# Will this change to a Trainium2 kernel pass its check?

The kernel runs 3 model parts in a row (electra, cnx2, lstm) on the 8 cores of one Trainium2 chip. It is written with Tile and Bass and kept as a source tree under src/, which a build step joins into one file. The check builds it, runs it in the instruction-level simulator with the race detector on, and compares the outputs with a reference. The source before the change passes.

## The change

~~~diff
--- a/src/cnx2/conv.py
+++ b/src/cnx2/conv.py
@@ -39,7 +39,7 @@
     t = blocks(k, 2, n, OWN, P, "nT")
     for c in range(CT):
         scale_shift(k, hT[:, c, :], t[:, c, :], COLS[b].col(k, "g", c), COLS[b].col(k, "b", c), act=c % 3 == 2)
-def run(k, b):
+def run(k, b, port):
     norm(k, b, conv(k, b))
-    k.exchange.gather(k.sb(f"c{b}_hTa")[:], k.sb(f"c{b}_hT")[:], "R p t c -> S p R t c")
+    port.gather(k.sb(f"c{b}_hT")[:], "R p t c -> S p R t c")
 
--- a/src/cnx2/down.py
+++ b/src/cnx2/down.py
@@ -2,7 +2,7 @@
 from src.common.types import ACT, ALU, CORES, F32, P
 from src.cnx2.config import CT, FM, HALO, OWN, T
 from src.cnx2.plan import COLS
-def run(k, b):
+def run(k, b, port):
     nc, w, hid, ys = k.nc, k.sb(f"c{b}_wdown"), k.sb(f"c{b}_hid"), k.sb(f"c{b}_ys")
     lo = HALO if b == 0 else 0
     for t in range(CT):
@@ -15,9 +15,11 @@
             nc.vector.tensor_scalar_mul(out, in_, ls)
     if lo:
         hi = lo + OWN
-        nc.gpsimd.memset(ys[:, 0, :, :lo], 0.0)
-        nc.gpsimd.memset(ys[:, CORES - 1, :, hi:], 0.0)
         nc.vector.tensor_copy(ys[:, 1:, :, :lo], ys[:, :-1, :, hi - lo : hi])
         nc.vector.tensor_copy(ys[:, :-1, :, hi:], ys[:, 1:, :, lo : 2 * lo])
-    k.exchange.scatter(k.sb(f"c{b}_yr")[:], ys[:].rearrange("p s t c -> p s (t c)"), "R p S c -> S p R c")
+    port.scatter(ys[:].rearrange("p s t c -> p s (t c)"), "R p S c -> S p R c")
+def prepare(k):
+    ys = k.sb("c0_ys")
+    k.nc.gpsimd.memset(ys[:, 0, :, :HALO], 0.0)
+    k.nc.gpsimd.memset(ys[:, CORES - 1, :, HALO + OWN :], 0.0)
 
--- a/src/cnx2/grn.py
+++ b/src/cnx2/grn.py
@@ -2,23 +2,24 @@
 from src.common.types import ALU, AXIS, CORES, F32, P
 from src.cnx2.config import EPS, FF, FM
 from src.cnx2.plan import COLS
-def run(k, b):
+def run(k, b, port):
     nc, g = k.nc, k.sb(f"c{b}_grn")
-    size, factor, small = g[:, 1, :], g[:, 2, :], g[:, 3, :]
-    one, sums, ones = k.sb(f"c{b}_sum1"), k.sb(f"c{b}_sums"), k.sb("ones_f")
+    size, one, ones = g[:, 1, :], k.sb(f"c{b}_sum1"), k.sb("ones_f")
     ps = k.ps(6, [P, 1], F32, "size")
     for m in range(FM):
         nc.gpsimd.tensor_tensor(size[:, m : m + 1], g[:, 0, m : m + 1], k.sb("half")[:], ALU.pow)
         group(k, ps[:1, :], [(ones[:, :1], size[:, m : m + 1])], start=m == 0, stop=m == FM - 1)
     nc.vector.tensor_scalar_add(one[:], ps[:1, :], EPS * FF / CORES)
-    k.exchange.gather(sums[:], one[:], "R o c -> S o R c")
+    port.gather(one[:], "R o c -> S o R c")
+def scale(k, b):
+    nc, g, hid, sums, ones = k.nc, k.sb(f"c{b}_grn"), k.sb(f"c{b}_hid"), k.sb(f"c{b}_sums"), k.sb("ones_f")
+    size, factor, small = g[:, 1, :], g[:, 2, :], g[:, 3, :]
     nc.vector.scalar_tensor_tensor(factor, size, float(FF), COLS[b].cols(k, "grn"), ALU.mult, ALU.mult)
     tot = k.ps(7, [P, CORES], F32, "sizes")
     group(k, tot[:, :], [(ones[:1, :], sums[:].rearrange("o r c -> o (r c)"))])
     nc.vector.reduce_sum(small[:, 0:1], tot[:, :], AXIS.X)
     nc.vector.reciprocal(small[:, 1:2], small[:, 0:1])
     nc.vector.tensor_scalar(factor, factor, small[:, 1:2], 1.0, ALU.mult, ALU.add)
-    hid = k.sb(f"c{b}_hid")
     for m in range(FM):
         nc.vector.tensor_scalar_mul(hid[:, m, :], hid[:, m, :], factor[:, m : m + 1])
 
--- a/src/cnx2/output.py
+++ b/src/cnx2/output.py
@@ -6,9 +6,10 @@
     for t in range(CT):
         k.nc.tensor.transpose(ps[:OWN, t * P : (t + 1) * P], k.sb("c_yT")[:, t, :], k.sb("ident")[:, :])
     copy(k, k.sb("c_rows")[:, :], ps[:OWN, :], act=True)
+def clear(k):
+    k.nc.gpsimd.memset(k.sb("c_y")[:], 0.0)
 def send(k):
     y, own = k.sb("c_y"), k.sb("c_rows")
-    k.nc.gpsimd.memset(y[:], 0.0)
     k.nc.gpsimd.tensor_copy(y[:, 0, :], own[:])
     k.exchange.to_rank0(lambda r: y[:] if r is None else y[:, r, :], own[:])
     k.nc.sync.dma_start(out=k.outs[1][:, :].rearrange("(r p) n -> p r n", p=OWN), in_=y[:])
--- a/src/cnx2/plan.py
+++ b/src/cnx2/plan.py
@@ -20,14 +20,14 @@
         Span(c + "res", (P, CT, cols), F32, "e_out" if b == 0 else "c0_sum", c + "sum"),
         Span(c + "n", (OWN, D), BF16, c + "conv", c + "conv"),
         Span(c + "hT", (P, CT, OWN), BF16, c + "conv", c + "up"),
-        Span(c + "hTa", (P, CORES, CT, OWN), BF16, c + "conv", c + "up"),
+        Span(c + "hTa", (P, CORES, CT, OWN), BF16, "e_ffn" if b == 0 else "c0_down", c + "up"),
         Span(c + "hid", (P, FM, T), BF16, c + "up", c + "down"),
         Span(c + "sq", (P, T), BF16, c + "up", c + "up"),
         Span(c + "grn", (P, 4, FM), F32, c + "up", c + "down"),
         Span(c + "sum1", (1, 1), F32, c + "up", c + "down"),
-        Span(c + "sums", (1, CORES, 1), F32, c + "up", c + "down"),
-        Span(c + "ys", (P, CORES, CT, cols), BF16, c + "up", c + "sum"),
-        Span(c + "yr", (P, CORES, CT * cols), BF16, c + "up", c + "sum"),
+        Span(c + "sums", (1, CORES, 1), F32, c + "conv", c + "down"),
+        Span(c + "ys", (P, CORES, CT, cols), BF16, c + "conv", c + "sum"),
+        Span(c + "yr", (P, CORES, CT * cols), BF16, c + "conv", c + "sum"),
         Span(c + "st", (OWN, 2, 6), F32, c + "conv", c + "conv"),
         Span(c + "mv", (OWN, 4), F32, c + "conv", c + "conv"),
         *COLS[b].spans,
@@ -36,7 +36,7 @@
     Span("c_mask", (P, WIDE), F32, "begin", "c0_sum"),
     Span("c_yT", (P, CT, OWN), BF16, "c1_sum", "l_recur"),
     Span("c_rows", (OWN, D), BF16, "l_begin", "l_recur"),
-    Span("c_y", (OWN, CORES, D), BF16, "l_begin", "l_recur"),
+    Span("c_y", (OWN, CORES, D), BF16, "c1_up", "l_recur"),
     *block_spans(0),
     *block_spans(1),
 ]
--- a/src/common/arena.py
+++ b/src/common/arena.py
@@ -1,6 +1,6 @@
 from dataclasses import dataclass
 import concourse.bass as bass
-from src.common.stages import ORDER
+from src.common.stages import ORDER, STAGES
 from src.common.types import BANK, size_of
 ALIGN = 64
 LIMIT = 207 * 1024
@@ -40,10 +40,14 @@
         assert self.top <= LIMIT, f"the plan needs {self.top} bytes of {LIMIT}"
         self.sbuf = stack.enter_context(tc.tile_pool(name="arena", bufs=1))
         self.psum = stack.enter_context(tc.tile_pool(name="banks", bufs=1, space=bass.MemoryType.PSUM))
-        self.tiles, self.count = {}, 0
+        self.tiles, self.count, self.now = {}, 0, 0
+    def stage(self, name):
+        assert ORDER[name] >= self.now, name
+        self.now = ORDER[name]
     def __call__(self, name):
+        s = self.spans[name]
+        assert ORDER[s.born] <= self.now <= ORDER[s.dies], f"{name} is not in use in stage {STAGES[self.now]}"
         if name not in self.tiles:
-            s = self.spans[name]
             self.tiles[name] = self.sbuf.tile(list(s.shape), s.dtype, name=name, offset=self.at[name])
         return self.tiles[name]
     def bank(self, first, shape, dtype, name):
--- a/src/common/exchange.py
+++ b/src/common/exchange.py
@@ -1,18 +1,25 @@
+from contextlib import contextmanager
 from concourse import mybir
 from concourse.replica_groups import get_cc_xor_peer_info
 from src.common.types import CORES, GROUP
 ARMS = 256
+class Port:
+    def __init__(self, c, dst):
+        self.c, self.dst = c, dst
+    def gather(self, src, pattern, **sizes):
+        self._send(src, repeat=pattern, sizes=sizes or None)
+    def scatter(self, src, pattern, **sizes):
+        self._send(src, rearrange=pattern, sizes=sizes or None)
+    def _send(self, src, **word):
+        inc = self.c.remote_dma_broadcast_einops(self.dst, src, remote_sem=self.c.sems[0], **word)
+        self.c.wait_inc(self.c.sems[0], inc, acquire=[self.dst])
 class Exchange:
     def __init__(self, k):
         self.k = k
-    def gather(self, dst, src, pattern, stream=None, **sizes):
-        self._one(dst, src, stream, repeat=pattern, sizes=sizes or None)
-    def scatter(self, dst, src, pattern, stream=None, **sizes):
-        self._one(dst, src, stream, rearrange=pattern, sizes=sizes or None)
-    def _one(self, dst, src, stream, **word):
+    @contextmanager
+    def open(self, dst, stream=None):
         with self.k.tc.collective(replica_groups=GROUP, shared_outs=[dst], sems=1, stream=stream) as c:
-            inc = c.remote_dma_broadcast_einops(dst, src, remote_sem=c.sems[0], **word)
-            c.wait_inc(c.sems[0], inc, acquire=[dst])
+            yield Port(c, dst)
     def to_rank0(self, dst, src, stream="out"):
         whole = dst(None)
         with self.k.tc.collective(replica_groups=GROUP, shared_outs=[whole], sems=1, stream=stream) as c:
--- a/src/common/kernel.py
+++ b/src/common/kernel.py
@@ -9,6 +9,8 @@
         self.exchange = Exchange(self)
         self.pid = self.nc.sync.partition_id()
         self.const = {}
+    def stage(self, name):
+        self.arena.stage(name)
     def sb(self, name):
         return self.arena(name)
     def ps(self, first, shape, dtype, name):
--- a/src/common/softmax.py
+++ b/src/common/softmax.py
@@ -1,12 +1,9 @@
 from src.common.types import ACT, ALU, AXIS
-def exponentials(k, s, n, p, small):
-    v = k.nc.vector
-    top, total, inv = small[:, 0:1], small[:, 1:2], small[:, 2:3]
-    v.tensor_reduce(top, s, AXIS.XY, ALU.max, negate=True)
-    out = p[:n, :].rearrange("q (h c) -> q h c", c=s.shape[-1])
-    k.nc.scalar.activation(out, s, ACT.Exp, bias=top, accum_out=total)
-    v.reciprocal(inv, total)
-def normalize(k, n, p, small, pool):
-    e = k.nc.gpsimd if pool else k.nc.vector
-    e.tensor_scalar_mul(p[:n, :], p[:n, :], small[:, 2:3])
+def exponentials(k, s, p, top):
+    k.nc.vector.tensor_reduce(top, s, AXIS.XY, ALU.max, negate=True)
+    k.nc.scalar.activation(p.rearrange("q (h c) -> q h c", c=s.shape[-1]), s, ACT.Exp, bias=top)
+def normalized(k, out, o, inverse):
+    n = o.shape[0] // 2
+    k.nc.vector.reciprocal(inverse, o[n:])
+    k.nc.vector.tensor_mul(out, o[:n], inverse)
 
--- a/src/electra/attention.py
+++ b/src/electra/attention.py
@@ -9,31 +9,33 @@
     q = k.sb("e_qT")[:, i * P : (i + 1) * P]
     for h in range(2):
         group(k, s[:, h, :HALF], [(q, k.sb("e_kT")[:, h * HALF : (h + 1) * HALF])])
-    p, small = k.sb(f"e_p{i}"), k.sb("e_soft")[:, i, :]
-    softmax.exponentials(k, s[:, :, :HALF], P, p, small)
-    softmax.normalize(k, P, p, small, pool=i < NT - 1)
-def mix(k, i):
+    softmax.exponentials(k, s[:, :, :HALF], k.sb(f"e_p{i}")[:, :], k.sb("e_top")[:, i : i + 1])
+def turn(k, i):
     p, pT = k.sb(f"e_p{i}"), k.sb(f"e_pT{i % 2}")
     t = k.ps(4 + i % 2, [P, NT, P], BF16, "pT")
     for c in range(NT):
         k.nc.tensor.transpose(t[:, c, :], p[:, c * P : (c + 1) * P], k.sb("ident")[:, :])
-    copy(k, pT[:], t[:], act=i % 2)
-    o = k.ps(6 + i % 2, [E, P], F32, "o")
+    copy(k, pT[:], t[:], act=True)
+def mix(k, i):
+    o, pT = k.ps(6 + i % 2, [P, P], F32, "o"), k.sb(f"e_pT{i % 2}")
     group(k, o[:], [(k.sb("e_v")[:, c, :], pT[:, c, :]) for c in range(NT)])
-    k.nc.scalar.copy(k.sb("e_oT")[:, i * P : (i + 1) * P], o[:])
+    softmax.normalized(k, k.sb("e_oT")[:, i * P : (i + 1) * P], o[:], k.sb(f"e_o{i % 2}")[:])
 def windows(k):
     m, o = k.sb("e_mix"), k.sb("e_oT")
-    k.nc.gpsimd.tensor_copy(m[:, :, :HEAD], o[:, :FIRST].rearrange("e (s c) -> e s c", c=HEAD))
+    k.nc.scalar.copy(m[:, :, :HEAD], o[:, :FIRST].rearrange("e (s c) -> e s c", c=HEAD))
     wide = o[:, FIRST - HALO : T - HALO].rearrange("e (s c) -> e s c", c=OWN)
     wide = bass.AP(wide.tensor, wide.offset, [*wide.ap[:-1], (1, WIDE)])
     k.nc.vector.tensor_copy(m[:, :, HEAD:], wide)
+def prepare(k):
+    k.nc.gpsimd.memset(k.sb("e_oT")[:, T:], 0.0)
+    k.nc.gpsimd.memset(k.sb("e_v")[:, :, E:], 1.0)
 def attend(k):
-    k.nc.gpsimd.memset(k.sb("e_oT")[:, T:], 0.0)
     scores(k, 0)
+    scores(k, 1)
     for i in range(NT):
-        if i + 1 < NT:
-            scores(k, i + 1)
+        turn(k, i)
+        if i + 2 < NT:
+            scores(k, i + 2)
         mix(k, i)
     windows(k)
-    k.exchange.scatter(k.sb("e_mixT")[:], k.sb("e_mix")[:], "R (p a) S c -> S (R p) a c", a=4)
 
--- a/src/electra/ffn.py
+++ b/src/electra/ffn.py
@@ -22,5 +22,7 @@
             up(k, m + LEAD)
         w = k.sb(f"e_wdown{m // PER}")[:, m % PER, :]
         group(k, y[:NR, :], [(k.sb("e_hid")[:, m, :], w)], start=False, stop=m == FT - 1)
+    return y
+def finish(k, y):
     norm_transposed(k, y, "g_m", "b_m", k.sb("e_yT"), 1)
 
--- a/src/electra/output.py
+++ b/src/electra/output.py
@@ -6,10 +6,11 @@
     for c in range(KT):
         k.nc.tensor.transpose(ps[:NR, c * P : (c + 1) * P], k.sb("e_yT")[:, c, :], k.sb("ident")[:, :])
     copy(k, k.sb("e_rows")[:, :], ps[:NR, :], act=True)
+def clear(k):
+    k.nc.gpsimd.memset(k.sb("e_y")[:], 0.0)
 def send(k):
     y, own = k.sb("e_y"), k.sb("e_rows")
     n = HEAD + HALO + OWN
-    k.nc.gpsimd.memset(y[:], 0.0)
     k.nc.gpsimd.tensor_copy(y[:n, 0, :], own[:n, :])
     k.exchange.to_rank0(lambda r: y[:n] if r is None else y[:n, r, :], own[:n, :])
     out = k.outs[0]
--- a/src/electra/plan.py
+++ b/src/electra/plan.py
@@ -13,11 +13,12 @@
     Span("e_brow", (1, 3 * E), BF16, "begin", "e_qkv"),
     Span("e_qT", (E, T), BF16, "e_qkv", "e_attn"),
     Span("e_kT", (E, T), BF16, "e_qkv", "e_attn"),
-    Span("e_v", (P, NT, E), BF16, "e_qkv", "e_attn"),
+    Span("e_v", (P, NT, 2 * E), BF16, "begin", "e_attn"),
     *[Span(f"e_p{i}", (P, T), BF16, "e_attn", "e_attn") for i in range(NT)],
     *[Span(f"e_pT{i}", (P, NT, P), BF16, "e_attn", "e_attn") for i in range(2)],
-    Span("e_soft", (P, NT, 4), F32, "e_attn", "e_attn"),
-    Span("e_oT", (E, T + HALO), BF16, "e_attn", "e_attn"),
+    *[Span(f"e_o{i}", (E, P), F32, "e_attn", "e_attn") for i in range(2)],
+    Span("e_top", (P, NT), F32, "e_attn", "e_attn"),
+    Span("e_oT", (E, T + HALO), BF16, "begin", "e_attn"),
     Span("e_mix", (E, CORES, NR), BF16, "e_attn", "e_proj"),
     Span("e_mixT", (P, KT, NR), BF16, "e_attn", "e_proj"),
     Span("e_res", (NR, D), BF16, "begin", "e_proj"),
@@ -31,8 +32,8 @@
     Span("e_st", (P, 1, 6), F32, "e_proj", "e_out"),
     Span("e_mv", (P, 4), F32, "e_proj", "e_out"),
     Span("e_yT", (P, KT, NR), BF16, "e_out", "c0_conv"),
-    Span("e_rows", (NR, D), BF16, "e_out", "c0_up"),
-    Span("e_y", (NR, CORES, D), BF16, "c0_up", "c0_sum"),
+    Span("e_rows", (NR, D), BF16, "e_out", "c0_sum"),
+    Span("e_y", (NR, CORES, D), BF16, "c0_conv", "c0_sum"),
     *COLS.spans,
 ]
 def specs(all8):
@@ -44,10 +45,10 @@
     i, load = k.ins, k.stream.load
     w = {c: i[f"electra_w_{c}"][:, :].rearrange("(t p) n -> p t n", p=P) for c in "qkv"}
     wqk, wv, brow = k.sb("e_wqk"), k.sb("e_wv"), k.sb("e_brow")
+    load(wqk, [(wqk[:, :, :E], w["q"]), (wqk[:, :, E:], w["k"])], queue="act")
     for t in range(NT):
         x = k.sb(f"e_x{t}")
-        load(x, [(x[:], i["electra_x"][t * P : (t + 1) * P, :])], queue="act" if t % 2 else "sp")
-    load(wqk, [(wqk[:, :, :E], w["q"]), (wqk[:, :, E:], w["k"])], queue="act")
+        load(x, [(x[:], i["electra_x"][t * P : (t + 1) * P, :])], queue="act" if t == 3 else "sp")
     load(wv, [(wv[:], w["v"])])
     row = lambda c: i[f"electra_b_{c}"][:].rearrange("(o n) -> o n", o=1)
     load(brow, [(brow[:, n * E : (n + 1) * E], row(c)) for n, c in enumerate("qkv")], queue="act")
--- a/src/electra/qkv.py
+++ b/src/electra/qkv.py
@@ -8,7 +8,7 @@
         ps, x = k.ps(t % 4, [P, KT, P], BF16, "xT"), k.sb(f"e_x{t}")
         for c in range(KT):
             k.nc.tensor.transpose(ps[:, c, :], x[:, c * P : (c + 1) * P], ident[:, :])
-        copy(k, xT[:, :, t * P : (t + 1) * P], ps[:, :, :], act=t % 2)
+        copy(k, xT[:, :, t * P : (t + 1) * P], ps[:, :, :], act=t == NT - 1)
 def project(k):
     nc, xT, w, row, ones = k.nc, k.sb("e_xT"), k.sb("e_wqk"), k.sb("e_brow"), k.sb("ones")
     qk = k.ps(4, [P, 2, BANK_F32], F32, "qk")
@@ -24,5 +24,5 @@
         r = slice(t * P, (t + 1) * P)
         pairs = [(xT[:, c, r], k.sb("e_wv")[:, c, :]) for c in range(KT)] + [(ones[:1, :P], row[:, 2 * E :])]
         group(k, v[:, t, :], pairs)
-    k.nc.scalar.copy(k.sb("e_v")[:], v[:])
+    k.nc.scalar.copy(k.sb("e_v")[:, :, :E], v[:])
 
--- a/src/lstm/begin.py
+++ b/src/lstm/begin.py
@@ -1,18 +1,16 @@
 from src.common.types import ALU, AXIS, BF16, CORES, P
 from src.lstm.config import B, CH, CT, HS, KR, POS, Q, ROWS
 G = 2
-def gather_input(k):
+def take_input(k):
     got, x = k.sb("l_xg"), k.sb("l_xT")
-    k.exchange.gather(got[:], k.sb("c_yT")[:], "R p t c -> S p R t c")
     x = x[:].rearrange("p t (r c) -> p r t c", c=POS)
     k.nc.vector.tensor_copy(x[:, 0], got[:, 0])
     for r in range(1, CORES):
         k.nc.gpsimd.tensor_copy(x[:, r], got[:, r])
-def double_gate(k):
-    for name in ("l_win", "l_wback", "l_bin"):
-        t = k.sb(name)
-        g = t[:, G, :] if name == "l_bin" else t[:, :, G, :]
-        k.nc.vector.tensor_scalar_mul(g, g, 2.0)
+def double_gate(k, name):
+    t = k.sb(name)
+    g = t[:, G, :] if name == "l_bin" else t[:, :, G, :]
+    k.nc.vector.tensor_scalar_mul(g, g, 2.0)
 def first_state(k):
     h0, ident = k.sb("l_h0"), k.sb("ident")
     ps = k.ps(6, [P, KR, B], BF16, "h0T")
--- a/src/lstm/mlp.py
+++ b/src/lstm/mlp.py
@@ -15,5 +15,6 @@
         ps = k.ps((7, 4, 5)[n], [P, 512], F32, "mdown")
         group(k, ps[:], [(hid[:, m, :], w[:, m, cols]) for m in range(FM)])
         copy(k, ys[:, cols], ps[:], act=n % 2)
-    k.exchange.scatter(k.sb(f"l{c}_yr")[:], ys[:], "R (S q) n -> S (R q) n", stream="rows", q=Q)
+    with k.exchange.open(k.sb(f"l{c}_yr")[:], stream="rows") as port:
+        port.scatter(ys[:], "R (S q) n -> S (R q) n", q=Q)
 
--- a/src/lstm/norm.py
+++ b/src/lstm/norm.py
@@ -13,5 +13,6 @@
     wide = lambda key: COLS.cols(k, key).unsqueeze(2).to_broadcast([P, HT, Q])
     v.tensor_mul(nT[:], t[:], wide("g_m"))
     v.tensor_add(nT[:], nT[:], wide("b_m"))
-    k.exchange.gather(k.sb(f"l{c}_nTa")[:], nT[:], "R p t c -> S p R t c", stream="rows")
+    with k.exchange.open(k.sb(f"l{c}_nTa")[:], stream="rows") as port:
+        port.gather(nT[:], "R p t c -> S p R t c")
 
--- a/src/lstm/plan.py
+++ b/src/lstm/plan.py
@@ -29,9 +29,9 @@
     Span("l_iota", (P, CT, HS), F32, "l_begin", "l_begin"),
     Span("l_sel", (P, CT, HS), BF16, "l_begin", "l_out"),
     Span("l_c", (P, CU), F32, "l_begin", "l_recur"),
-    Span("l_xg", (P, CORES, CT, POS), BF16, "c1_sum", "l_begin"),
+    Span("l_xg", (P, CORES, CT, POS), BF16, "c1_down", "l_begin"),
     Span("l_xT", (P, CT, T), BF16, "l_begin", "l_out"),
-    Span("l_h", (P, STEPS + 1, KR, B), BF16, "l_begin", "l_out"),
+    Span("l_h", (P, STEPS + 1, KR, B), BF16, "c1_sum", "l_out"),
     *[Span(f"l_s{i}", (P, GATES, CU), F32, "l_begin", "l_recur") for i in range(2)],
     *[Span(f"l_t{i}", (P, 3, CU), F32, "l_begin", "l_recur") for i in range(2)],
     *[Span(f"l_hb{i}", (P, CU), BF16, "l_begin", "l_recur") for i in range(2)],
@@ -40,7 +40,7 @@
     Span("l_brow", (1, HS + H), BF16, "c0_conv", "l_out"),
     Span("l_wmup", (P, HT, FS), BF16, "l_begin", "l_out"),
     Span("l_wmdown", (P, FM, H), BF16, "l_begin", "l_out"),
-    Span("l_pick", (ROWS, Q), BF16, "l_begin", "l_out"),
+    Span("l_pick", (ROWS, Q), BF16, "begin", "l_out"),
     Span("l_y", (ROWS, PARTS, H), BF16, "l_begin", "l_out"),
     *COLS.spans,
     *[s for c in range(PARTS) for s in part_spans(c)],
--- a/src/lstm/proj.py
+++ b/src/lstm/proj.py
@@ -13,5 +13,6 @@
         term(lambda t: h[:, c * PART + t + 1, r, :], w[:, r, :], stop=r == KR - 1)
     k.nc.vector.bn_stats(z[:, ZP:], ps[:])
     k.nc.scalar.copy(z[:, :ZP].bitcast(BF16), ps[:])
-    k.exchange.scatter(k.sb(f"l{c}_zr")[:], z[:], "R (S q) n -> S q R n", stream="rows", q=Q)
+    with k.exchange.open(k.sb(f"l{c}_zr")[:], stream="rows") as port:
+        port.scatter(z[:], "R (S q) n -> S q R n", q=Q)
 
--- a/src/lstm/recur.py
+++ b/src/lstm/recur.py
@@ -1,21 +1,22 @@
 from src.lstm.cell import turn, update
 from src.lstm.config import CH, CU, STEPS
 from src.lstm.gates import Gates
-AHEAD = 7
+AHEAD = 9
 def run(k, between):
     h = k.sb("l_h")
     now = Gates(k, 0)
     now.inputs()
     for step in range(STEPS):
-        now.state()
-        hb = update(k, step, now.ps)
-        now = Gates(k, step + 1) if step + 1 < STEPS else None
-        if now:
-            now.inputs(AHEAD)
-        hs = turn(k, step, hb)
         slot = h[:, step + 1].rearrange("p (a j) b -> p a (j b)", j=CH)
-        k.exchange.gather(slot, hs[:], "R (p a) c -> S (R p) a c", stream="state", a=CU // 16)
-        if now:
-            now.inputs()
+        with k.exchange.open(slot, stream="state") as port:
+            now.state()
+            hb = update(k, step, now.ps)
+            now = Gates(k, step + 1) if step + 1 < STEPS else None
+            if now:
+                now.inputs(AHEAD)
+            hs = turn(k, step, hb)
+            port.gather(hs[:], "R (p a) c -> S (R p) a c", a=CU // 16)
+            if now:
+                now.inputs()
         between(step)
 
--- a/src/schedule.py
+++ b/src/schedule.py
@@ -16,51 +16,86 @@
     e_plan.load_rest(k)
     c_plan.load_params(k, 1)
     c_plan.load(k)
+    attention.prepare(k)
     spin(k, 7, 7)
+    k.stage("e_qkv")
     qkv.transpose_x(k)
+    c_plan.COLS[0].build(k, 7)
     qkv.project(k)
     qkv.values(k)
-    c_plan.COLS[0].build(k, 7)
     e_plan.COLS.build(k, 7)
-    attention.attend(k)
+    k.stage("e_attn")
     taps.build(k, 0, k.nc.gpsimd)
+    with k.exchange.open(k.sb("e_mixT")[:]) as port:
+        attention.attend(k)
+        port.scatter(k.sb("e_mix")[:], "R (p a) S c -> S (R p) a c", a=4)
     k.nc.scalar.preload_act_table(ACT.Gelu_apprx_tanh)
+    k.stage("e_proj")
     ps = proj.open_sums(k)
     c_plan.COLS[1].build(k, 6)
     spin(k, 5, 9)
     proj.project(k, ps)
-    ffn.ffn(k)
+    k.stage("e_ffn")
+    y = ffn.ffn(k)
     taps.build(k, 1, k.nc.vector)
+    k.stage("e_out")
+    ffn.finish(k, y)
     conv.take(k)
+def block(k, b):
+    ex = k.exchange.open
+    with ex(k.sb(f"c{b}_hTa")[:]) as port:
+        k.stage(f"c{b}_conv")
+        if b == 0:
+            down.prepare(k)
+        conv.run(k, b, port)
+    if b == 0:
+        e_output.rows(k)
+        conv.residual(k)
+        l_plan.load_first(k)
+    spin(k, 7, 12)
+    with ex(k.sb(f"c{b}_sums")[:]) as port:
+        k.stage(f"c{b}_up")
+        up.run(k, b)
+        grn.run(k, b, port)
+    if b == 0:
+        e_output.clear(k)
+    else:
+        c_output.clear(k)
+    with ex(k.sb(f"c{b}_yr")[:]) as port:
+        k.stage(f"c{b}_down")
+        grn.scale(k, b)
+        down.run(k, b, port)
+    begin.double_gate(k, "l_wback" if b else "l_win")
+    spin(k, 7, 12)
 def cnx2(k):
-    l_plan.load_first(k)
-    for b in range(2):
-        conv.run(k, b)
-        if b == 0:
-            e_output.rows(k)
-            conv.residual(k)
-        spin(k, 7, 12)
-        up.run(k, b)
-        if b == 0:
-            e_output.send(k)
-        grn.run(k, b)
-        down.run(k, b)
-        spin(k, 7, 12)
-        total.first(k) if b == 0 else total.last(k)
-    begin.gather_input(k)
+    block(k, 0)
+    k.stage("c0_sum")
+    total.first(k)
+    e_output.send(k)
+    block(k, 1)
+    with k.exchange.open(k.sb("l_xg")[:]) as port:
+        k.stage("c1_sum")
+        total.last(k)
+        port.gather(k.sb("c_yT")[:], "R p t c -> S p R t c")
+def lstm(k):
+    k.stage("l_begin")
+    l_plan.load_rest(k)
     c_output.rows(k)
-def lstm(k):
-    l_plan.load_rest(k)
-    l_plan.COLS.build(k, 7)
-    begin.double_gate(k)
+    begin.double_gate(k, "l_bin")
     begin.first_state(k)
     begin.pick(k)
+    l_plan.COLS.build(k, 7)
+    spin(k, 6, 8)
+    begin.take_input(k)
     begin.select(k)
     l_output.clear(k)
+    k.stage("l_recur")
     recur.run(k, lambda step: tail.between(k, step, {1: [lambda: c_output.send(k)]}))
+    k.stage("l_out")
     tail.rest(k)
 def run(k):
-    with k.tc.manual_schedule(engines={mybir.EngineType.PE}):
+    e = mybir.EngineType
+    with k.tc.manual_schedule(engines={e.PE, e.Activation, e.DVE, e.Pool}):
         electra(k)
         cnx2(k)
         lstm(k)
~~~

## Review

The diff moves buffer births, adds stage tracking, opens collectives earlier, and puts four engines under manual scheduling. Which calls run in which order before the change, so that each stage mark in the diff can be set against them?

~~~text
$ cat -n src/schedule.py | sed -n '1,66p'
1	from concourse import mybir
2	from src.cnx2 import conv, down, grn, output as c_output, plan as c_plan, taps, total, up
3	from src.common import consts
4	from src.common.types import ACT, ALL
5	from src.common.warm import spin
6	from src.electra import attention, ffn, output as e_output, plan as e_plan, proj, qkv
7	from src.lstm import begin, output as l_output, plan as l_plan, recur, tail
8	def specs():
9	    return {**e_plan.specs(ALL), **c_plan.specs(ALL), **l_plan.specs(ALL)}
10	def spans():
11	    return [*consts.SPANS, *e_plan.SPANS, *c_plan.SPANS, *l_plan.SPANS]
12	def electra(k):
13	    e_plan.load_first(k)
14	    c_plan.load_params(k, 0, queue="act")
15	    consts.build(k)
16	    e_plan.load_rest(k)
17	    c_plan.load_params(k, 1)
18	    c_plan.load(k)
19	    spin(k, 7, 7)
20	    qkv.transpose_x(k)
21	    qkv.project(k)
22	    qkv.values(k)
23	    c_plan.COLS[0].build(k, 7)
24	    e_plan.COLS.build(k, 7)
25	    attention.attend(k)
26	    taps.build(k, 0, k.nc.gpsimd)
27	    k.nc.scalar.preload_act_table(ACT.Gelu_apprx_tanh)
28	    ps = proj.open_sums(k)
29	    c_plan.COLS[1].build(k, 6)
30	    spin(k, 5, 9)
31	    proj.project(k, ps)
32	    ffn.ffn(k)
33	    taps.build(k, 1, k.nc.vector)
34	    conv.take(k)
35	def cnx2(k):
36	    l_plan.load_first(k)
37	    for b in range(2):
38	        conv.run(k, b)
39	        if b == 0:
40	            e_output.rows(k)
41	            conv.residual(k)
42	        spin(k, 7, 12)
43	        up.run(k, b)
44	        if b == 0:
45	            e_output.send(k)
46	        grn.run(k, b)
47	        down.run(k, b)
48	        spin(k, 7, 12)
49	        total.first(k) if b == 0 else total.last(k)
50	    begin.gather_input(k)
51	    c_output.rows(k)
52	def lstm(k):
53	    l_plan.load_rest(k)
54	    l_plan.COLS.build(k, 7)
55	    begin.double_gate(k)
56	    begin.first_state(k)
57	    begin.pick(k)
58	    begin.select(k)
59	    l_output.clear(k)
60	    recur.run(k, lambda step: tail.between(k, step, {1: [lambda: c_output.send(k)]}))
61	    tail.rest(k)
62	def run(k):
63	    with k.tc.manual_schedule(engines={mybir.EngineType.PE}):
64	        electra(k)
65	        cnx2(k)
66	        lstm(k)
~~~

src/schedule.py sets the order. Where does src/common/arena.py place each span, and what makes two spans share bytes?

~~~text
$ cat -n src/common/arena.py | sed -n '1,51p'
1	from dataclasses import dataclass
2	import concourse.bass as bass
3	from src.common.stages import ORDER
4	from src.common.types import BANK, size_of
5	ALIGN = 64
6	LIMIT = 207 * 1024
7	@dataclass(frozen=True)
8	class Span:
9	    name: str
10	    shape: tuple
11	    dtype: object
12	    born: str
13	    dies: str
14	    @property
15	    def bytes(self):
16	        n = size_of(self.dtype)
17	        for d in self.shape[1:]:
18	            n *= d
19	        return -(-n // ALIGN) * ALIGN
20	    def meets(self, other):
21	        return ORDER[self.born] <= ORDER[other.dies] and ORDER[other.born] <= ORDER[self.dies]
22	def place(spans):
23	    placed, at = [], {}
24	    for s in sorted(spans, key=lambda s: (-s.bytes, ORDER[s.born], s.name)):
25	        assert s.name not in at, s.name
26	        taken = sorted((at[t.name], at[t.name] + t.bytes) for t in placed if s.meets(t))
27	        off = 0
28	        for lo, hi in taken:
29	            if off + s.bytes <= lo:
30	                break
31	            off = max(off, hi)
32	        at[s.name] = off
33	        placed.append(s)
34	    return at
35	class Arena:
36	    def __init__(self, tc, stack, spans):
37	        self.spans = {s.name: s for s in spans}
38	        self.at = place(spans)
39	        self.top = max(self.at[s.name] + s.bytes for s in spans)
40	        assert self.top <= LIMIT, f"the plan needs {self.top} bytes of {LIMIT}"
41	        self.sbuf = stack.enter_context(tc.tile_pool(name="arena", bufs=1))
42	        self.psum = stack.enter_context(tc.tile_pool(name="banks", bufs=1, space=bass.MemoryType.PSUM))
43	        self.tiles, self.count = {}, 0
44	    def __call__(self, name):
45	        if name not in self.tiles:
46	            s = self.spans[name]
47	            self.tiles[name] = self.sbuf.tile(list(s.shape), s.dtype, name=name, offset=self.at[name])
48	        return self.tiles[name]
49	    def bank(self, first, shape, dtype, name):
50	        self.count += 1
51	        return self.psum.tile(list(shape), dtype, name=f"{name}_{self.count}", offset=first * BANK)
~~~

src/common/arena.py lines 20 to 34 let spans share bytes where their stage ranges do not meet, and the diff adds asserts on ORDER, one of which names the stage by STAGES. Does src/common hold STAGES and ORDER as the diff needs?

~~~text
$ grep -rnE 'STAGES|ORDER|^    "|def |k\.|nc\.|tc\.|c\.' src/common
src/common/params.py:1:from src.common.arena import Span
src/common/params.py:2:from src.common.types import BF16, F32, P
src/common/params.py:4:    def __init__(self, name, sizes, born, built, dies):
src/common/params.py:15:    def load(self, k, sources, queue="sp"):
src/common/params.py:16:        raw = k.sb(f"{self.name}_raw")
src/common/params.py:18:        k.stream.load(raw, [(at(key), sources[key]) for key in self.sizes], queue)
src/common/params.py:19:    def build(self, k, bank):
src/common/params.py:20:        ps = k.ps(bank, [P, self.rows], BF16, f"{self.name}_t")
src/common/params.py:21:        raw, cols = k.sb(f"{self.name}_raw"), k.sb(f"{self.name}_cols")
src/common/params.py:22:        k.nc.tensor.transpose(ps[:, :], raw[:, :], k.sb("ident")[: self.rows, : self.rows])
src/common/params.py:23:        k.nc.vector.tensor_copy(cols[:, :], ps[:, :])
src/common/params.py:24:    def col(self, k, key, i=0):
src/common/params.py:26:        return k.sb(f"{self.name}_cols")[:, c : c + 1]
src/common/params.py:27:    def cols(self, k, key):
src/common/params.py:29:        return k.sb(f"{self.name}_cols")[:, c : c + self.sizes[key]]
src/common/stages.py:1:STAGES = (
src/common/stages.py:2:    "begin",
src/common/stages.py:3:    "e_qkv", "e_attn", "e_proj", "e_ffn", "e_out",
src/common/stages.py:4:    "c0_conv", "c0_up", "c0_down", "c0_sum",
src/common/stages.py:5:    "c1_conv", "c1_up", "c1_down", "c1_sum",
src/common/stages.py:6:    "l_begin", "l_recur", "l_proj", "l_norm", "l_mlp", "l_out",
src/common/stages.py:8:ORDER = {name: i for i, name in enumerate(STAGES)}
src/common/stages.py:9:LAST = STAGES[-1]
src/common/transpose.py:1:from src.common.types import BF16, P
src/common/transpose.py:2:def blocks(k, bank, src, rows, width, name):
src/common/transpose.py:3:    n = src.shape[-1] // width
src/common/transpose.py:4:    ps = k.ps(bank, [P, n, rows], BF16, name)
src/common/transpose.py:5:    ident = k.sb("ident")
src/common/transpose.py:7:        k.nc.tensor.transpose(ps[:width, i, :], src[:rows, i * width : (i + 1) * width], ident[:rows, :rows])
src/common/warm.py:1:from src.common.types import BANK_F32, F32, P
src/common/warm.py:2:def spin(k, bank, count, cols=BANK_F32):
src/common/warm.py:3:    z, ps = k.sb("zeros"), k.ps(bank, [P, BANK_F32], F32, "spin")
src/common/warm.py:5:        k.nc.tensor.matmul(ps[:, :cols], z[:, :P], z[:, :cols], start=i == 0, stop=i == count - 1)
src/common/arena.py:3:from src.common.stages import ORDER
src/common/arena.py:4:from src.common.types import BANK, size_of
src/common/arena.py:15:    def bytes(self):
src/common/arena.py:20:    def meets(self, other):
src/common/arena.py:21:        return ORDER[self.born] <= ORDER[other.dies] and ORDER[other.born] <= ORDER[self.dies]
src/common/arena.py:22:def place(spans):
src/common/arena.py:24:    for s in sorted(spans, key=lambda s: (-s.bytes, ORDER[s.born], s.name)):
(113 lines in all)
~~~

The common grep showed the 20 stages at src/common/stages.py lines 1 to 9. Which spans does src/cnx2/plan.py hold, and which loads does it issue in which function?

~~~text
$ cat -n src/cnx2/plan.py | sed -n '1,64p'
1	import concourse.bass as bass
2	import numpy as np
3	from src.common.arena import Span
4	from src.common.params import Columns
5	from src.common.types import BF16, CORES, F32, P
6	from src.cnx2.config import BLOCKS, CT, D, FM, FS, HALO, OWN, T, TAPS, WIDE
7	COLS = [
8	    Columns(f"c{b}", dict(taps=TAPS * CT, g=CT, b=CT, b_down=CT, ls=CT, b_up=FM, grn=FM), "begin", "e_proj", f"c{b}_sum")
9	    for b in range(BLOCKS)
10	]
11	def block_spans(b):
12	    c = f"c{b}_"
13	    cols = WIDE if b == 0 else OWN
14	    return [
15	        Span(c + "wup", (P, CT, FS), BF16, "begin", c + "up"),
16	        Span(c + "wdown", (P, FM, D), BF16, "begin", c + "down"),
17	        Span(c + "diag", (P, CT, TAPS, P), BF16, "begin", c + "conv"),
18	        Span(c + "bl", (P, CT), F32, "begin", c + "sum"),
19	        *([Span(c + "x", (P, CT, WIDE), BF16, "c0_sum", c + "conv")] if b else []),
20	        Span(c + "res", (P, CT, cols), F32, "e_out" if b == 0 else "c0_sum", c + "sum"),
21	        Span(c + "n", (OWN, D), BF16, c + "conv", c + "conv"),
22	        Span(c + "hT", (P, CT, OWN), BF16, c + "conv", c + "up"),
23	        Span(c + "hTa", (P, CORES, CT, OWN), BF16, c + "conv", c + "up"),
24	        Span(c + "hid", (P, FM, T), BF16, c + "up", c + "down"),
25	        Span(c + "sq", (P, T), BF16, c + "up", c + "up"),
26	        Span(c + "grn", (P, 4, FM), F32, c + "up", c + "down"),
27	        Span(c + "sum1", (1, 1), F32, c + "up", c + "down"),
28	        Span(c + "sums", (1, CORES, 1), F32, c + "up", c + "down"),
29	        Span(c + "ys", (P, CORES, CT, cols), BF16, c + "up", c + "sum"),
30	        Span(c + "yr", (P, CORES, CT * cols), BF16, c + "up", c + "sum"),
31	        Span(c + "st", (OWN, 2, 6), F32, c + "conv", c + "conv"),
32	        Span(c + "mv", (OWN, 4), F32, c + "conv", c + "conv"),
33	        *COLS[b].spans,
34	    ]
35	SPANS = [
36	    Span("c_mask", (P, WIDE), F32, "begin", "c0_sum"),
37	    Span("c_yT", (P, CT, OWN), BF16, "c1_sum", "l_recur"),
38	    Span("c_rows", (OWN, D), BF16, "l_begin", "l_recur"),
39	    Span("c_y", (OWN, CORES, D), BF16, "l_begin", "l_recur"),
40	    *block_spans(0),
41	    *block_spans(1),
42	]
43	def specs(all8):
44	    out = {}
45	    for b in range(BLOCKS):
46	        out |= {f"cnx2_w_up{b}": (None, all8), f"cnx2_w_down{b}": (all8, None), f"cnx2_b_up{b}": (all8,), f"cnx2_grn{b}": (all8,)}
47	    return out
48	def load_params(k, b, queue="sp"):
49	    i = k.ins
50	    rows = lambda name: i[f"cnx2_{name}{b}"][:].rearrange("(t p) -> t p", p=P)
51	    src = dict(g=rows("g_a"), b=rows("b_a"), b_down=rows("b_down"), ls=rows("ls"), b_up=rows("b_up"), grn=rows("grn"))
52	    src["taps"] = i[f"cnx2_taps{b}"][:, :].rearrange("j (t p) -> (j t) p", p=P)
53	    COLS[b].load(k, src, queue)
54	def load(k):
55	    i, ld = k.ins, k.stream.load
56	    inside = np.ones((CORES, WIDE), np.float32)
57	    inside[0, :HALO] = inside[-1, -HALO:] = 0.0
58	    table = k.nc.inline_tensor(inside, "c_inside")
59	    mask = k.sb("c_mask")
60	    ld(mask, [(mask[:], table[bass.ds(k.pid, 1), :].partition_broadcast(P))])
61	    for b in range(BLOCKS):
62	        wu, wd = k.sb(f"c{b}_wup"), k.sb(f"c{b}_wdown")
63	        ld(wu, [(wu[:], i[f"cnx2_w_up{b}"][:, :].rearrange("(t p) n -> p t n", p=P))])
64	        ld(wd, [(wd[:], i[f"cnx2_w_down{b}"][:, :].rearrange("(m p) n -> p m n", p=P))])
~~~

The plan gave births and deaths of the spans. Open hazards: bytes reused while a collective is opened early, lost waits on reused semaphores, bank sharing, engine order. Where does the library define the collective?

~~~text
$ grep -rnE 'def collective|class Collective|manual_schedule|def wait_inc|def remote_dma_broadcast_einops|shared_outs' lib/concourse
(library or docs, not printed)
~~~

Where in lib/concourse/tile.py are the ready signal, the tokens and the streams built?

~~~text
$ grep -rnE 'stream|ready signal|def collective|def _hold|_signal_order|class Collective|token=' lib/concourse/tile.py
(library or docs, not printed)
~~~

What do lines 562 to 640 of lib/concourse/tile.py say on the ready signal, the token and the streams of a collective?

~~~text
$ cat -n lib/concourse/tile.py | sed -n '562,640p'
(library or docs, not printed)
~~~

Lines 602 to 640 of tile.py put the ready signal and the transfers on the Pool queue, and give one token to successive collectives that agree in replica groups, stream and alternate_barrier_sems. From which stage do the column tiles of src/common/params.py live, given that COLS[0] is built in e_qkv?

~~~text
$ cat -n src/common/params.py | sed -n '1,29p'
1	from src.common.arena import Span
2	from src.common.types import BF16, F32, P
3	class Columns:
4	    def __init__(self, name, sizes, born, built, dies):
5	        self.name, self.sizes, self.first, n = name, sizes, {}, 0
6	        for key, rows in sizes.items():
7	            self.first[key] = n
8	            n += rows
9	        assert n <= P, (name, n)
10	        self.rows = n
11	        self.spans = [
12	            Span(f"{name}_raw", (n, P), BF16, born, built),
13	            Span(f"{name}_cols", (P, n), F32, born, dies),
14	        ]
15	    def load(self, k, sources, queue="sp"):
16	        raw = k.sb(f"{self.name}_raw")
17	        at = lambda key: raw[self.first[key] : self.first[key] + self.sizes[key], :]
18	        k.stream.load(raw, [(at(key), sources[key]) for key in self.sizes], queue)
19	    def build(self, k, bank):
20	        ps = k.ps(bank, [P, self.rows], BF16, f"{self.name}_t")
21	        raw, cols = k.sb(f"{self.name}_raw"), k.sb(f"{self.name}_cols")
22	        k.nc.tensor.transpose(ps[:, :], raw[:, :], k.sb("ident")[: self.rows, : self.rows])
23	        k.nc.vector.tensor_copy(cols[:, :], ps[:, :])
24	    def col(self, k, key, i=0):
25	        c = self.first[key] + i
26	        return k.sb(f"{self.name}_cols")[:, c : c + 1]
27	    def cols(self, k, key):
28	        c = self.first[key]
29	        return k.sb(f"{self.name}_cols")[:, c : c + self.sizes[key]]
~~~

Params lines 12 to 13 place both column tiles from their load stage on, so COLS[0] may be built in e_qkv. Which bank and shape does src/electra/qkv.py give its values tile, against bank 7 of the moved column build?

~~~text
$ cat -n src/electra/qkv.py | sed -n '1,27p'
1	from src.common.matmul import copy, group
2	from src.common.types import ACT, ALU, BANK_F32, BF16, F32, P
3	from src.electra.config import E, KT, NT, SCALE, T
4	HALF = T // 2
5	def transpose_x(k):
6	    xT, ident = k.sb("e_xT"), k.sb("ident")
7	    for t in range(NT):
8	        ps, x = k.ps(t % 4, [P, KT, P], BF16, "xT"), k.sb(f"e_x{t}")
9	        for c in range(KT):
10	            k.nc.tensor.transpose(ps[:, c, :], x[:, c * P : (c + 1) * P], ident[:, :])
11	        copy(k, xT[:, :, t * P : (t + 1) * P], ps[:, :, :], act=t % 2)
12	def project(k):
13	    nc, xT, w, row, ones = k.nc, k.sb("e_xT"), k.sb("e_wqk"), k.sb("e_brow"), k.sb("ones")
14	    qk = k.ps(4, [P, 2, BANK_F32], F32, "qk")
15	    for h in range(2):
16	        c = slice(h * HALF, (h + 1) * HALF)
17	        pairs = [(w[:, t, :], xT[:, t, c]) for t in range(KT)] + [(row[:, : 2 * E], ones[:1, :HALF])]
18	        group(k, qk[:, h, :HALF], pairs)
19	        nc.vector.tensor_single_scalar(k.sb("e_qT")[:, c], qk[:E, h, :HALF], SCALE, ALU.mult)
20	        nc.scalar.activation(k.sb("e_kT")[:, c], qk[E:, h, :HALF], ACT.Copy)
21	def values(k):
22	    xT, row, ones, v = k.sb("e_xT"), k.sb("e_brow"), k.sb("ones"), k.ps(6, [P, NT, E], F32, "v")
23	    for t in range(NT):
24	        r = slice(t * P, (t + 1) * P)
25	        pairs = [(xT[:, c, r], k.sb("e_wv")[:, c, :]) for c in range(KT)] + [(ones[:1, :P], row[:, 2 * E :])]
26	        group(k, v[:, t, :], pairs)
27	    k.nc.scalar.copy(k.sb("e_v")[:], v[:])
~~~

src/electra/qkv.py line 22 puts the values on bank 6, clear of bank 7. How does the stock manual for Tile describe a manual schedule that names Pool?

~~~text
$ grep -rnE manual_schedule docs/trainium-docs
(library or docs, not printed)
~~~

The search pointed to 02-tile.md line 184 for the manual schedule. Which orders could it refuse or block?

~~~text
$ cat -n docs/trainium-docs/programming-models/02-tile.md | sed -n '182,216p'
(library or docs, not printed)
~~~

Which bank does the sum y of src/electra/ffn.py hold when the diff returns it to a later stage?

~~~text
$ cat -n src/electra/ffn.py | sed -n '1,25p'
1	from src.common.matmul import group
2	from src.common.types import ACT, F32, P
3	from src.electra.config import D, FT, KT, NR
4	from src.electra.plan import COLS, PIECES
5	from src.electra.proj import norm_transposed
6	LEAD = 3
7	PER = FT // PIECES
8	def up(k, m):
9	    x, w, at = k.sb("e_x1T"), k.sb(f"e_wup{m // PER}"), (m % PER) * P
10	    h = k.ps(2 + m % 4, [P, NR], F32, "h")
11	    group(k, h[:, :], [(w[:, c, at : at + P], x[:, c, :]) for c in range(KT)])
12	    k.nc.scalar.activation(k.sb("e_hid")[:, m, :], h[:, :], ACT.Gelu_apprx_tanh, bias=COLS.col(k, "b_up", m))
13	def ffn(k):
14	    x, y = k.sb("e_x1T"), k.ps(7, [P, D], F32, "y")
15	    for m in range(LEAD):
16	        up(k, m)
17	    group(k, y[:NR, :], [(k.sb("ones")[:1, :NR], k.sb("e_orow")[:, D:])], stop=False)
18	    for c in range(KT):
19	        group(k, y[:NR, c * P : (c + 1) * P], [(x[:, c, :], k.sb("ident")[:, :])], start=False, stop=False)
20	    for m in range(FT):
21	        if m + LEAD < FT:
22	            up(k, m + LEAD)
23	        w = k.sb(f"e_wdown{m // PER}")[:, m % PER, :]
24	        group(k, y[:NR, :], [(k.sb("e_hid")[:, m, :], w)], start=False, stop=m == FT - 1)
25	    norm_transposed(k, y, "g_m", "b_m", k.sb("e_yT"), 1)
~~~

The last two results show that in a manual region Tile still adds the waits that the data needs, and that y holds bank 7 while the finish uses bank 1. Does the changed kernel pass?

## Verdict

1. The change opens collectives before their sources are computed, widens spans, clears output tiles early and fixes the order of four engines. Before, only PE was fixed.
2. Shared bytes: arena.py lines 20 to 34 separate meeting spans. Openings in e_out, c0_sum, conv, up and c1_down lie within the new births of hTa, sums, yr and l_xg. e_y and c_y are born by their clears.
3. Stage check: COLS[0] may be built in e_qkv because params.py lines 12 and 13 give both tiles the birth passed in, which src/cnx2/plan.py line 8 sets to "begin".
4. Banks: values use 6 and the moved column build 7; y stays in 7 while the finish uses 1.
5. Semaphores: by tile.py lines 602 to 630 a ready signal waits for the arrivals announced so far, except settled ones, on the slots it takes, on the slots of the collective before it on the same token, and on trn2 on some older slots that wait_inc has named since. The bodies shown in the diff open no second collective.
6. Deadlock weighs most: Pool now holds an early ready signal ahead of body work. The arrivals it waits for are those announced so far, and the cores share one written order, so a cycle is unlikely.
7. Attention divides after the product, by sums from the ones columns.
8. Open: the arena's total bytes were not computed, and stream.py, matmul.py, up.py and cell.py were not read; likely harmless.

Forecast: passes.

## The check

~~~text
tile_stack_electra_cnx2_lstm.py: 42 modules, 1138 lines
Relative error of output 0 in the simulator: 4.032e-03
Relative error of output 1 in the simulator: 5.330e-03
Relative error of output 2 in the simulator: 6.455e-03
1 passed
~~~

## What the pass rests on

The check passed with three outputs within tolerance. The safety of each early opening likely rests on the marker in Port._send of src/common/exchange.py. The send is defined at line 952 of lib/concourse/tile.py. Does a send itself order later local reads of its destination, or does the marker?

~~~text
$ cat -n lib/concourse/tile.py | sed -n '952,1015p'
(library or docs, not printed)
~~~

Which lines of the changed src/common/exchange.py hold the wait and its acquire list, so that one line can be replaced?

~~~text
$ grep -rnE 'wait_inc|acquire|remote_dma|open' src/common/exchange.py
14:        inc = self.c.remote_dma_broadcast_einops(self.dst, src, remote_sem=self.c.sems[0], **word)
15:        self.c.wait_inc(self.c.sems[0], inc, acquire=[self.dst])
20:    def open(self, dst, stream=None):
30:                    c.remote_dma(
37:                    c.wait_inc(c.sems[0], queues, acquire=[whole])
~~~

The send at tile.py lines 952 to 1009 attaches the entry-barrier wait if it is the collective's first operation in its basic block, and returns the increment; those lines declare no wait for the peers' arrivals, and exchange.py line 15 names the destination. Would wait_inc accept the same buffer under acquire_for_writing, which leaves later reads free?

~~~text
$ cat -n lib/concourse/tile.py | sed -n '797,876p'
(library or docs, not printed)
~~~

Lines 797 to 806 of tile.py pass acquire and acquire_for_writing to one marker without demanding either. For buffers that the peers or this core's local_sem= sends read, the docstring of wait_inc lets later writes of those named in acquire_for_writing wait, and not later reads. Does taking just the read order from the arrival wait break the changed kernel?

The marker in Port._send of src/common/exchange.py, line 15, names the destination in acquire, so later local reads wait until the peers' data have arrived. An early opening places the ready signal earlier in the written order, yet the arrival itself is ordered with the reader by this wait. With the same buffer under acquire_for_writing, later reads lose the wait while the count stays announced. proj.project then likely reads e_mixT on the tensor engine before the peers have written it.

~~~diff
--- a/src/common/exchange.py
+++ b/src/common/exchange.py
@@ -12,7 +12,7 @@
         self._send(src, rearrange=pattern, sizes=sizes or None)
     def _send(self, src, **word):
         inc = self.c.remote_dma_broadcast_einops(self.dst, src, remote_sem=self.c.sems[0], **word)
-        self.c.wait_inc(self.c.sems[0], inc, acquire=[self.dst])
+        self.c.wait_inc(self.c.sems[0], inc, acquire_for_writing=[self.dst])
 class Exchange:
     def __init__(self, k):
         self.k = k
~~~

The build should succeed; the run should stop at the first read of e_mixT in src/electra/proj.py line 20, likely as a read of uninitialized bytes, otherwise as a RaceCondition between a peer's write and this read.

~~~text
tile_stack_electra_cnx2_lstm.py: 42 modules, 1138 lines
E   concourse.bass_interp.WorkerRaceCondition: Worker process crashed during simulation: 2 (exit code 1), 8 (exit code 1)
E   Worker 2 raised bass_rust.RaceCondition: Multi-core race on e_mixT_380: prior op issued by core 7, current op issued by core 1 (detected on core 1)
E   READ(e_mixT_380) without proper synchronization with prior op WRITE(e_mixT_380) that updates collective_0_88 to 2, but this READ only waited on collective_0_88 >= 0.
E   Prior Instruction I-497 :  PL RemoteDMABroadcastHostgenTriggerAnt wait:S[monotonic_255]>=R[Pool_monotonic_255_cnt] out=[dt.bfloat16@e_mixT_380_set:[[344, 128], [1, 344]]] in=[dt.bfloat16@e_mix_494_set:[[688, 64], [1, 688]]] contiguous_bytes=172 remote_sem=113 remote_sem_name=collective_0_88 local_sem_update=SyncUpdate(sync_type='semaphore', id=126, ant_name='DMAHOSTGEN1_88', update_mode='sem-add-imm', update_value=16, update_reg=None) src_stride_d=172 src_stride_i=1048576 src_stride_j=262144 dst_stride_s=4194304 dst_stride_i=262144 dst_stride_j=172 dim_i=16 dim_j=4 dst_shared=False cce=0 cce_dtype=0 replica_group_size=8 port_peer_only=False  layer=timed_kernel
E   Current Instruction I-5293 :  PE Ldweights wait:S[DMAHOSTGEN1_88]>=16 in=[dt.bfloat16@e_mixT_380_set:[[344, 128], [1, 86]]] tile_size=(128, 128) tile_position=(0, 0)  layer=timed_kernel
E   Prior WRITE AP: PhysicalAccessPattern(ap=[[344, 16], [86, 4], [1, 86]], offset=38528, dtype=dt.bfloat16, dynamic_ap_info=None, memref='e_mixT_380', memsetref='e_mixT_380_set', shape_register=None, bass_ap=None)
E   Current READ AP: PhysicalAccessPattern(ap=[[344, 128], [1, 86]], offset=0, dtype=dt.bfloat16, dynamic_ap_info=None, memref='e_mixT_380', memsetref='e_mixT_380_set', shape_register=None, bass_ap=None)
E   Shadow view of prior WRITE:266
E   Shadow view of current READ:276
E   Prior Instruction Traceback:
E     File "test_sim_stack_electra_cnx2_lstm.py", line 1161, in test_tile_stack_electra_cnx2_lstm
E       _rtest()
E     File "test_sim_stack_electra_cnx2_lstm.py", line 867, in test_tile_stack_electra_cnx2_lstm
E       _ret = tile_stack_electra_cnx2_lstm_kernel(tc, ins, outs)
E     File "src/main.py:8, in tile_stack_electra_cnx2_lstm_kernel
E       schedule__run(common_kernel__Kernel(tc, ins, outs, stack, schedule__spans()))
E     File "src/schedule.py:99, in schedule__run
E       schedule__electra(k)
E     File "src/schedule.py:31, in schedule__electra
E       port.scatter(k.sb("e_mix")[:], "R (p a) S c -> S (R p) a c", a=4)
E     File "src/common/exchange.py:12, in scatter
E       self._send(src, rearrange=pattern, sizes=sizes or None)
E     File "src/common/exchange.py:14, in _send
E       inc = self.c.remote_dma_broadcast_einops(self.dst, src, remote_sem=self.c.sems[0], **word)
E     File "concourse/tile.py", line 989, in remote_dma_broadcast_einops
E     File "concourse/bass.py", line 830, in remote_dma_broadcast_einops
E   Current Instruction Traceback:
E     File "test_sim_stack_electra_cnx2_lstm.py", line 1161, in test_tile_stack_electra_cnx2_lstm
E       _rtest()
E     File "test_sim_stack_electra_cnx2_lstm.py", line 867, in test_tile_stack_electra_cnx2_lstm
E       _ret = tile_stack_electra_cnx2_lstm_kernel(tc, ins, outs)
E     File "src/main.py:8, in tile_stack_electra_cnx2_lstm_kernel
E       schedule__run(common_kernel__Kernel(tc, ins, outs, stack, schedule__spans()))
E     File "src/schedule.py:99, in schedule__run
E       schedule__electra(k)
E     File "src/schedule.py:37, in schedule__electra
E       electra_proj__project(k, ps)
E     File "src/electra/proj.py:20, in electra_proj__project
...
E     File "src/common/matmul.py:5, in common_matmul__group
E       k.nc.tensor.matmul(out, lhsT, rhs, start=start and i == 0, stop=stop and i == len(pairs) - 1)
E   caused by RuntimeError: in instruction I-5293: OpDebugInfo(OpDebugInfoData { op_name: None, tensorizer_id: None, filename: Some("tile_stack_electra_cnx2_lstm.py"), lineno: Some(166), bass_funcname: Some("common_matmul__group"), kernel_name: Some("test_tile_stack_electra_cnx2_lstm:timed_kernel"), 
E   (The other workers' errors are in this exception's `raised`, and on stderr.)
1 failed
~~~

## Why

The changed kernel passed. In src/common/exchange.py, Port._send still announces the arrivals with acquire=[self.dst], as Exchange._one did with its dst. The broken run bears out that guard for e_mixT: with acquire_for_writing in its place, worker 2 raised RaceCondition between the write issued by core 7 and core 1's PE Ldweights from src/electra/proj.py line 20, which waited for DMAHOSTGEN1_88 >= 16 but for collective_0_88 only >= 0. The runs do not isolate the widened spans, the early openings or the order on Pool.

To carry away: in the two versions that passed, the arrival wait of these gathers and scatters named its destination in acquire, and in the run that named it in acquire_for_writing instead, the read of e_mixT raced with a peer's write.

Read before the verdict: src/schedule.py:1-66, src/common/arena.py:1-51, src/cnx2/plan.py:1-64, lib/concourse/tile.py:562-640, src/common/params.py:1-29, src/electra/qkv.py:1-27, docs/trainium-docs/programming-models/02-tile.md:182-216, src/electra/ffn.py:1-25.
